# Will this change to a Trainium2 kernel pass its check?

The kernel runs 3 model parts in a row (pythia410, gru, glmedge) on the 8 cores of one Trainium2 chip. It is written with Tile and Bass and kept as a source tree under src/, which a build step joins into one file. The check builds it, runs it in the instruction-level simulator with the race detector on, and compares the outputs with a reference. The source before the change passes.

## The change

~~~diff
--- /dev/null
+++ b/src/common/exchange.py
@@ -0,0 +1,18 @@
+from concourse import mybir
+class Exchange:
+    def __init__(self, tc, lanes):
+        self.tc, self.pool, self.n = tc, lanes.pool, 0
+        self.sent, self.sends = tc.alloc_semaphore("sent"), 0
+    def gather(self, dst, src, pattern, *after):
+        return self._send(dst, src, dict(repeat=pattern), after)
+    def swap(self, dst, src, pattern, *after):
+        return self._send(dst, src, dict(rearrange=pattern), after)
+    def _send(self, dst, src, how, after):
+        g = self.pool.eng
+        arrive = self.tc.alloc_semaphore(f"arrive_{self.n}")
+        self.n += 1
+        self.pool.wait(*after)
+        ins = g.remote_dma_broadcast_einops(dst, src, remote_sem=arrive, local_sem=self.sent, **how)
+        self.sends += g.remote_dma_broadcast_local_sem_inc
+        return (arrive, ins.ins.remote_sem_inc()), (self.sent, self.sends)
+
--- /dev/null
+++ b/src/common/lanes.py
@@ -0,0 +1,18 @@
+class Lane:
+    def __init__(self, tc, eng, name):
+        self.eng, self.sem, self.n, self.seen = eng, tc.alloc_semaphore(f"lane_{name}"), 0, {}
+    def mark(self, ins):
+        ins.then_inc(self.sem, 1)
+        self.n += 1
+        return self.sem, self.n
+    def wait(self, *marks):
+        for sem, n in filter(None, marks):
+            if self.seen.get(sem.num, 0) < n:
+                self.eng.wait_ge(sem, n)
+                self.seen[sem.num] = n
+class Lanes:
+    def __init__(self, tc):
+        nc = tc.nc
+        self.pe, self.act, self.dve = Lane(tc, nc.tensor, "pe"), Lane(tc, nc.scalar, "act"), Lane(tc, nc.vector, "dve")
+        self.pool, self.sp = Lane(tc, nc.gpsimd, "pool"), Lane(tc, nc.sync, "sp")
+
--- a/src/gru/layer.py
+++ b/src/gru/layer.py
@@ -1,4 +1,8 @@
+from types import SimpleNamespace
 from src.common.base import ACT, ALL, ALU, BF16, F32, P, PSUM, bass, gather, identity, rsqrt
+from src.common.exchange import Exchange
+from src.common.lanes import Lanes
+from src.gru import steps
 N, KT = 512, 8
 def spec():
     n = "gru_"
@@ -38,12 +42,6 @@
         nc.sync.dma_start(out=x[:], in_=odd.rearrange("k p t -> p k t"))
         xm = cp.tile([P, N], BF16, name="xm")
         nc.sync.dma_start(out=xm[:], in_=odd[bass.ds(pid, 1)].rearrange("k p t -> (k p) t"))
-        drive = cp.tile([P, 3, N], F32, name="drive")
-        for g in range(3):
-            ps = mp.tile([P, 512], F32, name="ps", tag="mm")
-            for k in range(KT):
-                nc.tensor.matmul(ps[:], win[:, k, g, :], x[:, k, :], start=(k == 0), stop=(k == KT - 1))
-            nc.vector.tensor_scalar(drive[:, g, :], ps[:], col[:, 20 + g:21 + g], None, op0=ALU.add)
         h0 = cp.tile([64, 9, P], BF16, name="h0")
         nc.sync.dma_start(out=h0[:, 0:8, :], in_=i["h0"].rearrange("b (k p) -> b k p", p=P))
         nc.sync.dma_start(out=h0[:, 8, :], in_=i["h0"][:, bass.ds(pid * P, P)])
@@ -54,31 +52,22 @@
         nc.vector.tensor_copy(hT[:, 0], tps[:, 0:8])
         state = cp.tile([P, 64], F32, name="state")
         nc.vector.tensor_copy(state[:], tps[:, 8, :])
-        mine = cp.tile([P, 8, 64], BF16, name="mine")
-        for s in range(8):
-            ps = mp.tile([P, 3, 64], F32, name="rec", tag="mm")
-            for g in range(3):
-                for k in range(KT):
-                    nc.tensor.matmul(ps[:, g, :], wbk[:, k, g, :], hT[:, s, k, :], start=(k == 0), stop=(k == KT - 1))
-            ss = slice(s * 64, (s + 1) * 64)
-            a = wp.tile([P, 2, 64], F32, name="a")
-            nc.vector.tensor_tensor(a[:], ps[:, 0:2, :], drive[:, 0:2, ss], op=ALU.add)
-            th = wp.tile([P, 2, 64], F32, name="th")
-            nc.scalar.activation(th[:], a[:], ACT.Tanh, scale=0.5)
-            rb = wp.tile([P, 64], F32, name="rb")
-            nc.vector.scalar_tensor_tensor(rb[:], th[:, 0, :], 1.0, ps[:, 2, :], op0=ALU.add, op1=ALU.mult)
-            nn = wp.tile([P, 64], F32, name="nn")
-            nc.vector.scalar_tensor_tensor(nn[:], rb[:], 0.5, drive[:, 2, ss], op0=ALU.mult, op1=ALU.add)
-            nt = wp.tile([P, 64], F32, name="nt")
-            nc.scalar.activation(nt[:], nn[:], ACT.Tanh)
-            df = wp.tile([P, 64], F32, name="df")
-            nc.vector.tensor_tensor(df[:], state[:], nt[:], op=ALU.subtract)
-            zd = wp.tile([P, 64], F32, name="zd")
-            nc.vector.scalar_tensor_tensor(zd[:], th[:, 1, :], 1.0, df[:], op0=ALU.add, op1=ALU.mult)
-            nc.vector.scalar_tensor_tensor(state[:], zd[:], 0.5, nt[:], op0=ALU.mult, op1=ALU.add)
-            nc.vector.tensor_copy(mine[:, s, :], state[:])
-            every = gather(tc, f"g1s{s}", mine[:, s, :], (P, 64))
-            nc.sync.dma_start(out=hT[:, s + 1], in_=every.rearrange("k p t -> p k t"))
+        m = SimpleNamespace(x=x, win=win, wbk=wbk, ones=ones, hT=hT, state=state)
+        m.brow = cp.tile([1, 3, P], BF16, name="brow")
+        for g in range(3):
+            nc.sync.dma_start(out=m.brow[:, g, :], in_=i["b_in"].rearrange("(o c) -> o c", o=1)[:, bass.ds(pid * P + g * 1024, P)])
+        for k, w in (("th", 2), ("rb", 1), ("nt", 1), ("z", 1), ("u", 1), ("v", 1), ("w", 1)):
+            setattr(m, k, cp.tile([P, w * 64], F32, name=f"m_{k}"))
+        m.mine = cp.tile([P, 2, 64], BF16, name="m_mine")
+        m.banks = [tp.tile([P, 512], F32, name=f"bank{k}", tag="tps") for k in range(2)]
+        m.bank_free, m.sent, m.x_in, m.state_in, m.th_free = [None, None], [None, None], None, None, None
+        with tc.tile_critical(name="gru_steps"):
+            L = Lanes(tc)
+            X = Exchange(tc, L)
+            for s in range(8):
+                steps.step(L, X, m, s)
+            L.pe.wait(m.state_in)
+            L.pool.wait(*m.sent)
         ps = mp.tile([P, 512], F32, name="po", tag="mm")
         for k in range(KT):
             nc.tensor.matmul(ps[:].rearrange("p (s t) -> p s t", t=64), wo[:, k, :], hT[:, 1:9, k, :], start=(k == 0), stop=(k == KT - 1))
--- /dev/null
+++ b/src/gru/steps.py
@@ -0,0 +1,37 @@
+from src.common.base import ACT, ALU
+KT, B = 8, 64
+def step(L, X, m, s):
+    pe, act, dve = L.pe, L.act, L.dve
+    bank = m.banks[s % 2]
+    r, z, nd, nb = (bank[:, a * B:(a + 1) * B] for a in range(4))
+    nc, ss = pe.eng, slice(s * B, (s + 1) * B)
+    pe.wait(m.x_in, m.bank_free[s % 2])
+    for g, out in enumerate((r, z, nd)):
+        nc.matmul(out, m.brow[0:1, g, :], m.ones[0:1, 0:B], start=(g == 0), stop=False)
+        for k in range(KT):
+            nc.matmul(out, m.win[:, k, g, :], m.x[:, k, ss], start=False, stop=False)
+    pe.wait(m.state_in)
+    for g, out in ((0, r), (1, z), (2, nb)):
+        for k in range(KT):
+            ins = nc.matmul(out, m.wbk[:, k, g, :], m.hT[:, s, k, :], start=False, stop=(g == 2 and k == KT - 1))
+    done = pe.mark(ins)
+    act.wait(done, m.th_free)
+    t = act.mark(act.eng.activation(m.th[:], bank[:, 0:2 * B], ACT.Tanh, scale=0.5))
+    dve.wait(t, done)
+    a = dve.mark(dve.eng.scalar_tensor_tensor(m.rb[:], m.th[:, 0:B], 1.0, nb, op0=ALU.add, op1=ALU.mult))
+    dve.wait(a)
+    a = dve.mark(dve.eng.scalar_tensor_tensor(m.rb[:], m.rb[:], 0.5, nd, op0=ALU.mult, op1=ALU.add))
+    m.bank_free[s % 2] = a
+    act.wait(a)
+    n = act.mark(act.eng.activation(m.nt[:], m.rb[:], ACT.Tanh))
+    zz = dve.mark(dve.eng.tensor_scalar(m.z[:], m.th[:, B:2 * B], 0.5, 0.5, op0=ALU.mult, op1=ALU.add))
+    dve.wait(zz)
+    m.th_free = dve.mark(dve.eng.tensor_scalar(m.u[:], m.z[:], -1.0, 1.0, op0=ALU.mult, op1=ALU.add))
+    v = dve.mark(dve.eng.tensor_tensor(m.v[:], m.z[:], m.state[:], op=ALU.mult))
+    dve.wait(n, m.th_free)
+    w = dve.mark(dve.eng.tensor_tensor(m.w[:], m.nt[:], m.u[:], op=ALU.mult))
+    dve.wait(w, v, m.sent[s % 2])
+    out = dve.mark(dve.eng.tensor_tensor(m.mine[:, s % 2, :], m.w[:], m.v[:], op=ALU.add))
+    dve.mark(dve.eng.tensor_tensor(m.state[:], m.w[:], m.v[:], op=ALU.add))
+    m.state_in, m.sent[s % 2] = X.gather(m.hT[:, s + 1], m.mine[:, s % 2, :], "R p t -> S p R t", out)
+
~~~

## Review

No result has been printed yet; the diff replaces the per-step tiles of the recurrence in src/gru/layer.py with a tile_critical block that uses hand-made semaphores. What do the lines of src/gru/layer.py before the change show about pools and the tiles x, win, wbk, ones, hT and state?

~~~text
$ cat -n src/gru/layer.py | sed -n '1,80p'
1	from src.common.base import ACT, ALL, ALU, BF16, F32, P, PSUM, bass, gather, identity, rsqrt
2	N, KT = 512, 8
3	def spec():
4	    n = "gru_"
5	    cols = {n + k: (None, ALL) for k in ("w_o", "w_mup", "w_mdown")}
6	    vecs = {n + k: (ALL,) for k in ("b_o", "b_mup", "b_mdown")}
7	    return cols | vecs
8	def run(tc, ins, odd, out):
9	    nc = tc.nc
10	    i = {k.removeprefix("gru_"): v for k, v in ins.items() if k.startswith("gru_")}
11	    pid = nc.sync.partition_id()
12	    with tc.tile_pool(name="g1c", bufs=1) as cp, tc.tile_pool(name="g1w", bufs=2) as wp, \
13	            tc.tile_pool(name="g1m", bufs=4, space=PSUM) as mp, tc.tile_pool(name="g1t", bufs=2, space=PSUM) as tp:
14	        ident = cp.tile([P, P], BF16, name="ident")
15	        identity(nc, ident)
16	        ones = cp.tile([P, P], BF16, name="ones")
17	        nc.gpsimd.memset(ones[:], 1.0)
18	        vr = cp.tile([23, P], BF16, name="vr")
19	        for r, k, n in ((0, "g_m", 8), (8, "b_m", 8), (16, "b_mup", 2), (18, "b_o", 1), (19, "b_mdown", 1)):
20	            nc.sync.dma_start(out=vr[r:r + n, :], in_=i[k].rearrange("(k p) -> k p", p=P))
21	        for g in range(3):
22	            nc.sync.dma_start(out=vr[20 + g:21 + g, :], in_=i["b_in"].rearrange("(o c) -> o c", o=1)[:, bass.ds(pid * P + g * 1024, P)])
23	        tps = tp.tile([P, 1024], BF16, name="tps")
24	        nc.tensor.transpose(tps[:, 0:23], vr[:, :], ident[0:23, 0:23])
25	        col = cp.tile([P, 23], F32, name="col")
26	        nc.vector.tensor_copy(col[:], tps[:, 0:23])
27	        win = cp.tile([P, KT, 3, P], BF16, name="win")
28	        wbk = cp.tile([P, KT, 3, P], BF16, name="wbk")
29	        for w, k in ((win, "w_in"), (wbk, "w_back")):
30	            for g in range(3):
31	                nc.sync.dma_start(out=w[:, :, g, :], in_=i[k].rearrange("(k p) c -> p k c", p=P)[:, :, bass.ds(pid * P + g * 1024, P)])
32	        wo = cp.tile([P, KT, P], BF16, name="wo")
33	        wup = cp.tile([P, KT, 2 * P], BF16, name="wup")
34	        wdn = cp.tile([P, 16, P], BF16, name="wdn")
35	        for w, k in ((wo, "w_o"), (wup, "w_mup"), (wdn, "w_mdown")):
36	            nc.scalar.dma_start(out=w[:], in_=i[k].rearrange("(k p) c -> p k c", p=P))
37	        x = cp.tile([P, KT, N], BF16, name="x")
38	        nc.sync.dma_start(out=x[:], in_=odd.rearrange("k p t -> p k t"))
39	        xm = cp.tile([P, N], BF16, name="xm")
40	        nc.sync.dma_start(out=xm[:], in_=odd[bass.ds(pid, 1)].rearrange("k p t -> (k p) t"))
41	        drive = cp.tile([P, 3, N], F32, name="drive")
42	        for g in range(3):
43	            ps = mp.tile([P, 512], F32, name="ps", tag="mm")
44	            for k in range(KT):
45	                nc.tensor.matmul(ps[:], win[:, k, g, :], x[:, k, :], start=(k == 0), stop=(k == KT - 1))
46	            nc.vector.tensor_scalar(drive[:, g, :], ps[:], col[:, 20 + g:21 + g], None, op0=ALU.add)
47	        h0 = cp.tile([64, 9, P], BF16, name="h0")
48	        nc.sync.dma_start(out=h0[:, 0:8, :], in_=i["h0"].rearrange("b (k p) -> b k p", p=P))
49	        nc.sync.dma_start(out=h0[:, 8, :], in_=i["h0"][:, bass.ds(pid * P, P)])
50	        hT = cp.tile([P, 9, KT, 64], BF16, name="hT")
51	        tps = tp.tile([P, 9, 64], BF16, name="tps")
52	        for k in range(9):
53	            nc.tensor.transpose(tps[:, k, :], h0[:, k, :], ident[0:64, 0:64])
54	        nc.vector.tensor_copy(hT[:, 0], tps[:, 0:8])
55	        state = cp.tile([P, 64], F32, name="state")
56	        nc.vector.tensor_copy(state[:], tps[:, 8, :])
57	        mine = cp.tile([P, 8, 64], BF16, name="mine")
58	        for s in range(8):
59	            ps = mp.tile([P, 3, 64], F32, name="rec", tag="mm")
60	            for g in range(3):
61	                for k in range(KT):
62	                    nc.tensor.matmul(ps[:, g, :], wbk[:, k, g, :], hT[:, s, k, :], start=(k == 0), stop=(k == KT - 1))
63	            ss = slice(s * 64, (s + 1) * 64)
64	            a = wp.tile([P, 2, 64], F32, name="a")
65	            nc.vector.tensor_tensor(a[:], ps[:, 0:2, :], drive[:, 0:2, ss], op=ALU.add)
66	            th = wp.tile([P, 2, 64], F32, name="th")
67	            nc.scalar.activation(th[:], a[:], ACT.Tanh, scale=0.5)
68	            rb = wp.tile([P, 64], F32, name="rb")
69	            nc.vector.scalar_tensor_tensor(rb[:], th[:, 0, :], 1.0, ps[:, 2, :], op0=ALU.add, op1=ALU.mult)
70	            nn = wp.tile([P, 64], F32, name="nn")
71	            nc.vector.scalar_tensor_tensor(nn[:], rb[:], 0.5, drive[:, 2, ss], op0=ALU.mult, op1=ALU.add)
72	            nt = wp.tile([P, 64], F32, name="nt")
73	            nc.scalar.activation(nt[:], nn[:], ACT.Tanh)
74	            df = wp.tile([P, 64], F32, name="df")
75	            nc.vector.tensor_tensor(df[:], state[:], nt[:], op=ALU.subtract)
76	            zd = wp.tile([P, 64], F32, name="zd")
77	            nc.vector.scalar_tensor_tensor(zd[:], th[:, 1, :], 1.0, df[:], op0=ALU.add, op1=ALU.mult)
78	            nc.vector.scalar_tensor_tensor(state[:], zd[:], 0.5, nt[:], op0=ALU.mult, op1=ALU.add)
79	            nc.vector.tensor_copy(mine[:, s, :], state[:])
80	            every = gather(tc, f"g1s{s}", mine[:, s, :], (P, 64))
~~~

Those lines show pools g1c, g1w, g1m and g1t, the loads of x, win and wbk on the sync queue, and the loop up to line 80; they stop before the code after the loop. Hazards to settle: one start flag per PSUM bank, the two banks in tag tps, the shared count sent, peer writes into hT, fresh arrive semaphores. Which accesses follow the loop?

~~~text
$ cat -n src/gru/layer.py | sed -n '80,140p'
80	            every = gather(tc, f"g1s{s}", mine[:, s, :], (P, 64))
81	            nc.sync.dma_start(out=hT[:, s + 1], in_=every.rearrange("k p t -> p k t"))
82	        ps = mp.tile([P, 512], F32, name="po", tag="mm")
83	        for k in range(KT):
84	            nc.tensor.matmul(ps[:].rearrange("p (s t) -> p s t", t=64), wo[:, k, :], hT[:, 1:9, k, :], start=(k == 0), stop=(k == KT - 1))
85	        x1 = cp.tile([P, N], F32, name="x1")
86	        nc.vector.scalar_tensor_tensor(x1[:], ps[:], col[:, 18:19], xm[:], op0=ALU.add, op1=ALU.add)
87	        x1b = cp.tile([P, N], BF16, name="x1b")
88	        nc.vector.tensor_copy(x1b[:], x1[:])
89	        every = gather(tc, "g1x1", x1b[:], (P, N))
90	        xa = cp.tile([P, KT, N], BF16, name="xa")
91	        nc.sync.dma_start(out=xa[:], in_=every.rearrange("k p t -> p k t"))
92	        ps = mp.tile([P, 512], F32, name="pm", tag="mm")
93	        for k in range(KT):
94	            nc.tensor.matmul(ps[:], ones[:], xa[:, k, :], start=(k == 0), stop=(k == KT - 1))
95	        mean = cp.tile([P, N], F32, name="mean")
96	        nc.scalar.mul(mean[:], ps[:], 1.0 / 1024)
97	        c = cp.tile([P, KT, N], BF16, name="c")
98	        sq = cp.tile([P, KT, N], BF16, name="sq")
99	        nc.vector.tensor_tensor(c[:], xa[:], mean[:].unsqueeze(1).to_broadcast([P, KT, N]), op=ALU.subtract)
100	        nc.scalar.square(sq[:], c[:])
101	        ps = mp.tile([P, 512], F32, name="pv", tag="mm")
102	        for k in range(KT):
103	            nc.tensor.matmul(ps[:], ones[:], sq[:, k, :], start=(k == 0), stop=(k == KT - 1))
104	        var = cp.tile([P, N], F32, name="var")
105	        nc.scalar.mul(var[:], ps[:], 1.0 / 1024)
106	        rs = cp.tile([P, N], F32, name="rs")
107	        rsqrt(nc, wp, rs[:], var[:], 1e-5)
108	        h = cp.tile([P, KT, N], BF16, name="h")
109	        nc.vector.tensor_tensor(h[:], c[:], rs[:].unsqueeze(1).to_broadcast([P, KT, N]), op=ALU.mult)
110	        for k in range(KT):
111	            nc.vector.tensor_scalar(h[:, k, :], h[:, k, :], col[:, k:k + 1], col[:, 8 + k:9 + k], op0=ALU.mult, op1=ALU.add)
112	        hid = cp.tile([P, 2, N], BF16, name="hid")
113	        for u in range(2):
114	            ps = mp.tile([P, 512], F32, name="pu", tag="mm")
115	            for k in range(KT):
116	                nc.tensor.matmul(ps[:], wup[:, k, u * P:(u + 1) * P], h[:, k, :], start=(k == 0), stop=(k == KT - 1))
117	            nc.scalar.activation(hid[:, u, :], ps[:], ACT.Relu, bias=col[:, 16 + u:17 + u])
118	        every = gather(tc, "g1h", hid[:].rearrange("p u t -> p (u t)"), (P, 2 * N))
119	        ha = cp.tile([P, 16, N], BF16, name="ha")
120	        for k in range(8):
121	            nc.sync.dma_start(out=ha[:, 2 * k:2 * k + 2, :], in_=every[k].rearrange("p (u t) -> p u t", u=2))
122	        ps = mp.tile([P, 512], F32, name="py", tag="mm")
123	        for k in range(16):
124	            nc.tensor.matmul(ps[:], wdn[:, k, :], ha[:, k, :], start=(k == 0), stop=(k == 15))
125	        y1 = cp.tile([P, N], F32, name="y1")
126	        nc.vector.scalar_tensor_tensor(y1[:], ps[:], col[:, 19:20], x1[:], op0=ALU.add, op1=ALU.add)
127	        y1b = cp.tile([P, N], BF16, name="y1b")
128	        nc.vector.tensor_copy(y1b[:], y1[:])
129	        rows = cp.tile([P, 4, P], BF16, name="rows")
130	        tps = tp.tile([P, 4, P], BF16, name="tpr")
131	        for t in range(4):
132	            nc.tensor.transpose(tps[:, t, :], y1b[:, t * P:(t + 1) * P], ident[:])
133	        nc.vector.tensor_copy(rows[:], tps[:])
134	        every = gather(tc, "g1o", rows[:].rearrange("p t c -> p (t c)"), (P, N))
135	        for c in range(8):
136	            nc.sync.dma_start(out=out.rearrange("(t p) c -> p t c", p=P)[:, :, c * P:(c + 1) * P], in_=every[c].rearrange("p (t c) -> p t c", c=P))
137	        return gather(tc, "g1y", y1b[:, 0:48], (P, 48)), every
~~~

The remaining hazards need the primitives: where in lib/concourse are remote_dma_broadcast_einops, remote_dma_broadcast_local_sem_inc, remote_sem_inc, tile_critical and alloc_semaphore defined?

~~~text
$ grep -rnE 'remote_dma_broadcast|def remote_sem_inc|def tile_critical|def alloc_semaphore|pending_zero|zero_region' lib/concourse
(library or docs, not printed)
~~~

After the loop, line 84 reads hT slots 1 to 8 and line 130 takes a tile from the g1t pool. The grep pointed to lib/concourse/tile_rust.pyi lines 734 and 849 for alloc_semaphore and tile_critical. What do the lines near 849 state about entry waits, exit waits, tile accesses and peers inside a critical block?

~~~text
$ cat -n lib/concourse/tile_rust.pyi | sed -n '845,924p'
(library or docs, not printed)
~~~

Lines 845 to 924 of tile_rust.pyi hold signatures without bodies, so entry waits, exit waits and peers stay unanswered. Open hazards: bank start flag, tag tps slots, the shared sent count, peers writing hT early, arrive counts reached before a reset. Which pages of docs state the rules for critical blocks, remote writes, fresh semaphores and zeroing of a bank?

~~~text
$ grep -rnE 'tile_critical|remote_dma|fresh|local_sem|peer|start=(True|False)|has_written|2 ?KB|zero region' docs
(library or docs, not printed)
~~~

The grep pointed to engines/06-advanced-details.md lines 154 and 155, whose rule makes one first-matmul flag clear, on TRN2, a bank's bits in the partition quadrants written, so that the next unflagged write to an element there overwrites once; to engines/05-dma-engines.md line 152, which warns of two DMAs that are in flight on the same semaphore; and to collectives.md line 380, which puts a remote DMA into a peer after a handshake in a replica group that includes the peer.

~~~text
$ grep -rnE '[Cc]ritical|remote|alloc_semaphore|another core|peer' docs/trainium-docs/programming-models/02-tile.md
(library or docs, not printed)
~~~

The page says that Tile adds no waits between the instructions of a section's body (line 118). Which pools, barriers, collectives and calls of run come before the critical section in src?

~~~text
$ grep -rnE 'barrier|collective|handshake|tile_pool|\.run\(|def gather|gather\(tc|TileContext|semaphore|sem_clear|remote_|tile_critical' src
src/main.py:7:    odd = pythia.run(tc, ins, outs[0])
src/main.py:8:    yT, rows = gru.run(tc, ins, odd, outs[1])
src/main.py:9:    glm.run(tc, ins, yT, rows, outs[2])
src/gru/layer.py:12:    with tc.tile_pool(name="g1c", bufs=1) as cp, tc.tile_pool(name="g1w", bufs=2) as wp, \
src/gru/layer.py:13:            tc.tile_pool(name="g1m", bufs=4, space=PSUM) as mp, tc.tile_pool(name="g1t", bufs=2, space=PSUM) as tp:
src/gru/layer.py:80:            every = gather(tc, f"g1s{s}", mine[:, s, :], (P, 64))
src/gru/layer.py:89:        every = gather(tc, "g1x1", x1b[:], (P, N))
src/gru/layer.py:118:        every = gather(tc, "g1h", hid[:].rearrange("p u t -> p (u t)"), (P, 2 * N))
src/gru/layer.py:134:        every = gather(tc, "g1o", rows[:].rearrange("p t c -> p (t c)"), (P, N))
src/gru/layer.py:137:        return gather(tc, "g1y", y1b[:, 0:48], (P, 48)), every
src/common/base.py:3:from concourse.kernels.custom_comms import collective
src/common/base.py:23:def gather(tc, name, src, shape):
src/common/base.py:28:    collective(tc, "AllGather", ALU.bypass, [list(range(CORES))], ins=[mine[:, :]], outs=[every[:, :, :]])
src/common/base.py:35:    collective(tc, "ReduceScatter", ALU.add, [list(range(CORES))], ins=[parts[:, :, :]], outs=[mine[:, :]])
src/pythia410/layer.py:13:    with tc.tile_pool(name="p1c", bufs=1) as cp, tc.tile_pool(name="p1w", bufs=2) as wp, \
src/pythia410/layer.py:14:            tc.tile_pool(name="p1m", bufs=3, space=PSUM) as mp, tc.tile_pool(name="p1t", bufs=2, space=PSUM) as tp:
src/pythia410/layer.py:182:        every = gather(tc, "p1ag", rows[:].rearrange("p t c -> p (t c)"), (P, T))
src/pythia410/layer.py:187:        return gather(tc, "p1odd", odd[:], (P, 512))
src/glmedge/layer.py:11:    with tc.tile_pool(name="e1c", bufs=1) as cp, tc.tile_pool(name="e1w", bufs=2) as wp, \
src/glmedge/layer.py:12:            tc.tile_pool(name="e1m", bufs=3, space=PSUM) as mp, tc.tile_pool(name="e1t", bufs=2, space=PSUM) as tp:
src/glmedge/layer.py:131:        every = gather(tc, "e1m", mix[:].rearrange("p g b -> p (g b)"), (P, 4 * B))
src/glmedge/layer.py:144:        every = gather(tc, "e1o", yb[:], (48, 256))
~~~

Apart from the collectives at src/common/base.py lines 28 and 35, the grep shows no line of src with a barrier or handshake: pythia.run ends with gather p1odd at line 187 of src/pythia410/layer.py, then gru.run starts. Also open is the wait on sent for one transfer while the next is in flight. Where does lib/concourse judge semaphore races and local_sem order of remote transfers?

~~~text
$ grep -rnE '[Ss]emaphore race|SemaphoreRace|sem_race|ambiguous|in flight.*(local_sem|semaphore)|local_sem.*(order|once|flight|send)|(different|other|later) (increments|sends?)|class .*[Rr]ace' lib/concourse
(library or docs, not printed)
~~~

The grep did not show the rule itself; it pointed to lib/concourse/race_detector.pyi lines 41 to 112, where the exception classes and the detector stand, and to users of local_sem. Do the lines around that class state how the detector treats increments from two transfers in flight on one semaphore?

~~~text
$ cat -n lib/concourse/race_detector.pyi | sed -n '38,117p'
(library or docs, not printed)
~~~

Those lines name the exceptions, a bank conflict rule for unordered engines, and a SenderClock that a remote transfer carries to its target; the treatment of two transfers on one semaphore is not shown. Do other lines of lib/concourse state what a partial wait on local_sem proves, how sends queue, and what fresh means?

~~~text
$ grep -rnE '(sends|DMAs|groups|transfers|broadcasts)\b.*\b(share|shares|same|one)\b.*(semaphore|local_sem|send_sem)|local_sem.*(FIFO|ordered|in order|earlier|previous)|(earlier|previous) (send|broadcast).*(local_sem|semaphore|queue)|`fresh|fresh=True' lib/concourse
(library or docs, not printed)
~~~

No line stated a rule for partial waits; the grep pointed to lib/concourse/tile_rust.pyi line 742, where fresh is described against a poison set, and the earlier grep pointed to lib/concourse/tile.py line 647, beside remote_dma_broadcast_local_sem_inc. Do tile.py lines 622 to 701 say how local_sem counts may be waited for and what handshake a broadcast needs?

~~~text
$ cat -n lib/concourse/tile.py | sed -n '622,701p'
(library or docs, not printed)
~~~

For a slot of a collective's sems given as local_sem, lines 653 and 654 of tile.py forbid further sends after a wait_inc that is not executed by Pool, because a later send may finish first and complete the count; lines 669 to 682 give an example with tc.collective, which src/common/exchange.py does not use. In lib/concourse/bass_interp.py, do the lines on local_sem and remote transfers order the completions of two broadcasts?

~~~text
$ grep -rnE 'local_sem|done_val|on_remote_dma|remote_dma_id|RemoteDmaReceived|sender_clock|in order of (issue|arrival)|FIFO' lib/concourse/bass_interp.py
(library or docs, not printed)
~~~

The lines of bass_interp.py that the grep found show no order between the completions of two broadcasts. Still open are late readers in src/pythia410/layer.py of bytes that hT takes, and the origin of the arrive ids. Does the partial wait on sent stop the changed kernel?

## Verdict

1. The change replaces tiles ordered by Tile and the gathers of layer.py line 80 with a tile_critical body; by 02-tile.md line 118, Tile itself puts no wait between two instructions of such a body.
2. Bank flags: the start on r clears the bank's bits, so z, nd and nb overwrite first (06-advanced-details.md lines 154 and 155). Closed.
3. Bank reuse: act reads before t, dve waits t, and bank_free is the later nd read. Closed by steps.py.
4. th, rb, z, u, v, w and state: th_free, n and the first dve.wait(a) of the next step cover the earlier reads and writes. Closed.
5. hT: slots 1 to 8 each have their own arrive semaphore, awaited by PE before it reads. The diff adds no handshake before peers write slot 1; the gathers p1ag and p1odd (src/pythia410/layer.py lines 182 and 187) come earlier. Late readers of those bytes and the ids of the arrive semaphores were not read; open, likely harmless.
6. The heaviest risk is sent. Each broadcast adds to one semaphore. At step 2 dve waits for the count of send 0 while send 1 is already issued, and Pool waits for sent only after step 7. For a slot of a collective's sems, tile.py lines 653 and 654 forbid further sends after a wait_inc that is not executed by Pool, since a later send can complete the count; 05-dma-engines.md line 152 gives a like warning for two DMAs in flight on the same semaphore. A semaphore race is likely.

Forecast: semaphore race.

## The check

~~~text
tile_stack_pythia410_gru_glmedge.py: 8 modules, 584 lines
E   concourse.bass_interp.WorkerRaceCondition: Worker process crashed during simulation: 1 (exit code 1), 2 (exit code 1), 3 (exit code 1), 4 (exit code 1), 5 (exit code 1), 6 (exit code 1), 7 (exit code 1), 8 (exit code 1)
E   Worker 1 raised bass_rust.SemaphoreRace: DVE (I-2331) waits for semaphore $109 sent >= 16, which can be met by Pool (I-2184) (incremented it to 16) and also by Pool (I-2258) (incremented it to 32): on hardware the wait may pass after either.
E   (The other workers' errors are in this exception's `raised`, and on stderr.)
1 failed
~~~

## Finding the cause

The check answered that the DVE wait for sent at 16 (I-2331) can be met by the Pool increments to 16 or to 32, so the partial wait does fail the run. Which lines of src now set, add to or wait for sent and sends?

~~~text
$ grep -rnE '\bsent\b|\bsends\b|Exchange|\.gather\(|\.swap\(|_send\(' src
src/gru/layer.py:3:from src.common.exchange import Exchange
src/gru/layer.py:63:        m.bank_free, m.sent, m.x_in, m.state_in, m.th_free = [None, None], [None, None], None, None, None
src/gru/layer.py:66:            X = Exchange(tc, L)
src/gru/layer.py:70:            L.pool.wait(*m.sent)
src/gru/steps.py:33:    dve.wait(w, v, m.sent[s % 2])
src/gru/steps.py:36:    m.state_in, m.sent[s % 2] = X.gather(m.hT[:, s + 1], m.mine[:, s % 2, :], "R p t -> S p R t", out)
src/common/exchange.py:2:class Exchange:
src/common/exchange.py:5:        self.sent, self.sends = tc.alloc_semaphore("sent"), 0
src/common/exchange.py:7:        return self._send(dst, src, dict(repeat=pattern), after)
src/common/exchange.py:9:        return self._send(dst, src, dict(rearrange=pattern), after)
src/common/exchange.py:10:    def _send(self, dst, src, how, after):
src/common/exchange.py:15:        ins = g.remote_dma_broadcast_einops(dst, src, remote_sem=arrive, local_sem=self.sent, **how)
src/common/exchange.py:16:        self.sends += g.remote_dma_broadcast_local_sem_inc
src/common/exchange.py:17:        return (arrive, ins.ins.remote_sem_inc()), (self.sent, self.sends)
~~~

Does check.log hold further messages from the race detector, on other workers, other semaphores or other tiles, beside the one on sent?

~~~text
$ grep -rnE 'SemaphoreRace|RaceCondition|raised|Error|waits for semaphore' check.log
29:bass_rust.SemaphoreRace: DVE (I-2331) waits for semaphore $109 sent >= 16, which can be met by Pool (I-2184) (incremented it to 16) and also by Pool (I-2258) (incremented it to 32): on hardware the wait may pass after either.
43:bass_rust.SemaphoreRace: DVE (I-2331) waits for semaphore $109 sent >= 16, which can be met by Pool (I-2184) (incremented it to 16) and also by Pool (I-2258) (incremented it to 32): on hardware the wait may pass after either.
57:bass_rust.SemaphoreRace: DVE (I-2331) waits for semaphore $109 sent >= 16, which can be met by Pool (I-2184) (incremented it to 16) and also by Pool (I-2258) (incremented it to 32): on hardware the wait may pass after either.
71:bass_rust.SemaphoreRace: DVE (I-2331) waits for semaphore $109 sent >= 16, which can be met by Pool (I-2184) (incremented it to 16) and also by Pool (I-2258) (incremented it to 32): on hardware the wait may pass after either.
85:bass_rust.SemaphoreRace: DVE (I-2331) waits for semaphore $109 sent >= 16, which can be met by Pool (I-2184) (incremented it to 16) and also by Pool (I-2258) (incremented it to 32): on hardware the wait may pass after either.
99:bass_rust.SemaphoreRace: DVE (I-2331) waits for semaphore $109 sent >= 16, which can be met by Pool (I-2184) (incremented it to 16) and also by Pool (I-2258) (incremented it to 32): on hardware the wait may pass after either.
113:bass_rust.SemaphoreRace: DVE (I-2331) waits for semaphore $109 sent >= 16, which can be met by Pool (I-2184) (incremented it to 16) and also by Pool (I-2258) (incremented it to 32): on hardware the wait may pass after either.
127:bass_rust.SemaphoreRace: DVE (I-2331) waits for semaphore $109 sent >= 16, which can be met by Pool (I-2184) (incremented it to 16) and also by Pool (I-2258) (incremented it to 32): on hardware the wait may pass after either.
141:E   concourse.bass_interp.WorkerRaceCondition: Worker process crashed during simulation: 1 (exit code 1), 2 (exit code 1), 3 (exit code 1), 4 (exit code 1), 5 (exit code 1), 6 (exit code 1), 7 (exit code 1), 8 (exit code 1)
142:E   Worker 1 raised bass_rust.SemaphoreRace: DVE (I-2331) waits for semaphore $109 sent >= 16, which can be met by Pool (I-2184) (incremented it to 16) and also by Pool (I-2258) (incremented it to 32): on hardware the wait may pass after either.
143:E   (The other workers' errors are in this exception's `raised`, and on stderr.)
~~~

The greps show one semaphore sent that all broadcasts share, made at line 5 of src/common/exchange.py, and the same message on all eight workers in check.log, with no other race named. The patch gives even and odd broadcasts a semaphore and a count each. Does the check then accept the waits of DVE and Pool, and does another error appear?

The message names the DVE wait for sent >= 16, which Pool's first broadcast (to 16) or second broadcast (to 32) can meet. Line 5 of src/common/exchange.py, added by the change, allocates one semaphore that all broadcasts share, and line 16 adds each increment to one running count. At step 2, line 33 of src/gru/steps.py waits for the count of broadcast 0 before it overwrites m.mine slot 0, while broadcast 1, which reads slot 1, has already been issued and nothing on this core orders its completion after that of broadcast 0. With a semaphore per parity, broadcast 2 goes out only after the DVE write that follows the wait, so the increment awaited on that semaphore has one source.

~~~diff
--- a/src/common/exchange.py
+++ b/src/common/exchange.py
@@ -2,7 +2,7 @@
 class Exchange:
     def __init__(self, tc, lanes):
         self.tc, self.pool, self.n = tc, lanes.pool, 0
-        self.sent, self.sends = tc.alloc_semaphore("sent"), 0
+        self.sent, self.sends = [tc.alloc_semaphore(f"sent_{k}") for k in range(2)], [0, 0]
     def gather(self, dst, src, pattern, *after):
         return self._send(dst, src, dict(repeat=pattern), after)
     def swap(self, dst, src, pattern, *after):
@@ -10,9 +10,10 @@
     def _send(self, dst, src, how, after):
         g = self.pool.eng
         arrive = self.tc.alloc_semaphore(f"arrive_{self.n}")
+        k = self.n % 2
         self.n += 1
         self.pool.wait(*after)
-        ins = g.remote_dma_broadcast_einops(dst, src, remote_sem=arrive, local_sem=self.sent, **how)
-        self.sends += g.remote_dma_broadcast_local_sem_inc
-        return (arrive, ins.ins.remote_sem_inc()), (self.sent, self.sends)
+        ins = g.remote_dma_broadcast_einops(dst, src, remote_sem=arrive, local_sem=self.sent[k], **how)
+        self.sends[k] += g.remote_dma_broadcast_local_sem_inc
+        return (arrive, ins.ins.remote_sem_inc()), (self.sent[k], self.sends[k])
 
~~~

The semaphore race on sent should disappear, because each wait on a parity semaphore then has one possible source for its count, and the kernel likely passes. The remaining risk is a peer's early write into hT, whose earlier readers in src/pythia410/layer.py were not read.

~~~text
tile_stack_pythia410_gru_glmedge.py: 8 modules, 585 lines
Relative error of output 0 in the simulator: 3.741e-03
Relative error of output 1 in the simulator: 5.032e-03
Relative error of output 2 in the simulator: 6.120e-03
1 passed
~~~

The fix was run again with one part left out at a time (lines of the changed kernel):
- src/common/exchange.py:5: needed; without it: E   TypeError: 'bass_rust.SemaphoreHandle' object is not subscriptable
- src/common/exchange.py:13: needed; without it: E   NameError: name 'k' is not defined
- src/common/exchange.py:15: needed; without it: E   TypeError: 'list' object is not an instance of 'SemaphoreHandle'

## Why

In src/common/exchange.py the change gave all eight broadcasts one semaphore, sent, with one running count. At step 2, src/gru/steps.py line 33 makes DVE wait for sent >= 16 before it overwrites slot 0 of m.mine, while broadcast 1, which reads slot 1, has already been issued. The SemaphoreRace message says that the Pool increment to 16 or the one to 32 can meet that wait. The patch changed only this bookkeeping, to one semaphore and one count for each parity, and the check passed. The reruns with parts left out ended in a TypeError or a NameError and add nothing on the race.

In these runs, a DVE wait on a count that two issued broadcasts both raised failed, while waits on a count for each parity passed, as did the source before the change, which has no hand-made semaphore in src.

Read before the verdict: src/gru/layer.py:1-80, src/gru/layer.py:80-140, lib/concourse/tile_rust.pyi:845-924, lib/concourse/race_detector.pyi:38-117, lib/concourse/tile.py:622-701.
